# Will this change to a Trainium2 kernel pass its check?

The kernel runs 3 model parts in a row (nomic, lumina, bloom560) on the 8 cores of one Trainium2 chip. It is written with Tile and Bass and kept as a source tree under src/, which a build step joins into one file. The check builds it, runs it in the instruction-level simulator with the race detector on, and compares the outputs with a reference. The source before the change passes.

## The change

~~~diff
--- a/src/bloom/out.py
+++ b/src/bloom/out.py
@@ -1,5 +1,5 @@
 from src.common.exchange import parts_to_all, to_first
-from src.common.glu import two_halves
+from src.common.glu import copy_out, two_halves
 from src.common.mm import accumulate, strided
 from src.bloom.config import B, FT, KD
 from src.bloom.norm import norm, summed, vector
@@ -52,7 +52,7 @@
                       lambda cols: [t["b_wd"][:, m, cols] for m in range(FT)], t["b_parts"][0:B, :])
     return exchange.post("b_parts", to_first(lambda r: t["b_parts"][B * r:B * (r + 1), :], t["b_parts"][0:B, :]), [mark])
 def total(core, came):
-    t, v, pe = core.t, core.nc.vector, core.nc.tensor
+    t, pe = core.t, core.nc.tensor
     core.stream.need(pe, "b_bias")
     for m in (came, *came.own):
         m.wait(pe)
@@ -63,6 +63,6 @@
         for k in range(KD):
             for x in (t["b_xT"], t["b_xlow"]):
                 pe.matmul(strided(ps, k), lhsT=x[:, k, :], rhs=core.c["ident"][:, 64 * j:64 * (j + 1)], start=False, stop=False, skip_group_check=True)
-        core.pe.by(accumulate(core, ps, [(t["b_ones"][:, :], t["b_bias"][:, cols])], start=False)).wait(v)
-        core.dve.by(v.tensor_copy(t["b_out"][:, cols], ps))
+        done = core.pe.by(accumulate(core, ps, [(t["b_ones"][:, :], t["b_bias"][:, cols])], start=False))
+        core.stored.setdefault("b_out", []).append(copy_out(core, j, t["b_out"][:, cols], ps, done))
 
--- a/src/schedule.py
+++ b/src/schedule.py
@@ -16,11 +16,13 @@
     for m in (core.pe.mark(), core.dve.mark(), core.pool.mark(), *(c.mark() for name, c in core.counts.items() if name.endswith("_left"))):
         m.wait(act)
     end = fin.by(act.activation(core.t["done"][:, :], core.c["eps1e-05"][0:1, :], mybir.ActivationFunctionType.Copy))
-    stored = {"b_out": [core.dve.mark()], "n_y0": [core.counts["n_y0"].mark()], **core.stored}
+    stored = {"n_y0": [core.counts["n_y0"].mark()], **core.stored}
     for name, marks in stored.items():
         tensor = core.dram[name] if name in core.dram else core.t[name]
         for mark in marks:
             done.setdefault((mark.count.sem, mark.n), []).append(tensor[:, :])
+    for count in (core.act, core.dve):
+        done.setdefault((count.sem, count.n), [])
     others = [t[:] for t in core.arena.tensors if t is not core.t["b_out"]]
     done.setdefault((end.count.sem, end.n), []).extend([*others, core.banks.all[:, :]])
 def run(tc, ins, outs):
~~~

## Review

The diff replaces a vector copy in total of src/bloom/out.py by copy_out and moves the b_out marks into core.stored. Where in src are copy_out, core.stored and b_out defined, set and read?

~~~text
$ grep -rnE 'copy_out|stored|b_out|two_halves' src
src/bloom/flow.py:2:from src.bloom import out as b_out
src/bloom/flow.py:10:    b_out.prepare(core)
src/bloom/flow.py:18:    came = b_out.project(core, exchange)
src/bloom/flow.py:21:    yield from b_out.add(core, came)
src/bloom/flow.py:22:    yield from b_out.ffn(core)
src/bloom/flow.py:23:    b_out.split(core)
src/bloom/flow.py:25:    core.b_came = b_out.parts(core, exchange)
src/bloom/plan.py:49:    e.take("b_out", [B, D], BF16)
src/bloom/cache.py:2:from src.common.glu import copy_out
src/bloom/cache.py:20:    mark = copy_out(core, two % 4 == 1, out, ps, done)
src/bloom/out.py:2:from src.common.glu import two_halves
src/bloom/out.py:15:    mark = two_halves(core, core.side.next(), B, [t["b_mixT"][:, :]], lambda cols: [t["b_wo"][:, cols]], t["b_oparts"][0:B, :])
src/bloom/out.py:51:    mark = two_halves(core, core.side.next(), B, [t["b_hid"][:, m, :] for m in range(FT)],
src/bloom/out.py:67:        core.dve.by(v.tensor_copy(t["b_out"][:, cols], ps))
src/schedule.py:19:    stored = {"b_out": [core.dve.mark()], "n_y0": [core.counts["n_y0"].mark()], **core.stored}
src/schedule.py:20:    for name, marks in stored.items():
src/schedule.py:24:    others = [t[:] for t in core.arena.tensors if t is not core.t["b_out"]]
src/schedule.py:49:                nc.sync.dma_start(out=outs[2][:, :], in_=core.t["b_out"][:, :])
src/common/core.py:19:        self.stored = {}
src/common/glu.py:47:def two_halves(core, bank, rows, lhsT, weights, out, gate=None):
src/common/glu.py:63:def copy_out(core, on_act, out, ps, done):
src/nomic/ffn.py:1:from src.common.glu import copy_out, first_tiles, tile
src/nomic/ffn.py:40:        marks.append(copy_out(core, j, t["n_part_main"][:, HALF * j:HALF * (j + 1)], ps, done))
src/nomic/ffn.py:46:    return copy_out(core, j, core.t["n_part_rest"][REST:2 * REST, HALF * j:HALF * (j + 1)], ps[REST:2 * REST, :], done)
src/lumina/handover.py:2:from src.common.glu import copy_out
src/lumina/handover.py:19:        marks.append(copy_out(core, j == 0, t["l_xnT"][:, 0, ks, :], ps, done))
src/lumina/flow.py:5:from src.bloom import out as b_out
src/lumina/flow.py:97:    b_out.total(core, core.b_came)
src/lumina/finish.py:25:    core.stored.setdefault(f"l_y1{store}", []).append(exchange.post(f"l_y1{q}", moves, [mark], FAR, "l_y1"))
src/lumina/ffn.py:3:from src.common.glu import copy_out, first_tiles, tile, two_halves
src/lumina/ffn.py:72:    mark = two_halves(core, core.side.next(), NEXT, [t["l_hidb"][:, m, :] for m in range(EARLY)],
src/lumina/ffn.py:93:    mark = copy_out(core, True, t["l_part"][:, cols], ps, _down(core, core.l_units, slice(BLOCK, PAIR), cols, ps, between))
src/lumina/qkv.py:1:from src.common.glu import copy_out
src/lumina/qkv.py:28:    bank.give(copy_out(core, b % 2 or b > 3, t["l_V"][:, b, :, 0:64], ps.rearrange("p (h e) -> p h e", e=64), done))
~~~

The grep put copy_out at line 63 of src/common/glu.py, stored at lines 19 and 20 of src/schedule.py and the store of b_out at line 49. What does src/schedule.py do with the marks, the dictionary done and the final waits around these lines?

~~~text
$ cat -n src/schedule.py | sed -n '1,75p'
1	from concourse import mybir
2	from src.bloom import plan as b_plan
3	from src.common.arena import Region
4	from src.common.core import BF16, F32, Core
5	from src.common.exchange import Exchange
6	from src.common.layout import LOW, W
7	from src.common.stages import END, N_PREP
8	from src.lumina import flow as lumina
9	from src.lumina import plan as l_plan
10	from src.lumina.ffn import STORES
11	from src.nomic import flow as nomic
12	from src.nomic import plan as n_plan
13	from src.nomic.config import D, T
14	def finished(core, done):
15	    act, fin = core.nc.scalar, core.count("fin")
16	    for m in (core.pe.mark(), core.dve.mark(), core.pool.mark(), *(c.mark() for name, c in core.counts.items() if name.endswith("_left"))):
17	        m.wait(act)
18	    end = fin.by(act.activation(core.t["done"][:, :], core.c["eps1e-05"][0:1, :], mybir.ActivationFunctionType.Copy))
19	    stored = {"b_out": [core.dve.mark()], "n_y0": [core.counts["n_y0"].mark()], **core.stored}
20	    for name, marks in stored.items():
21	        tensor = core.dram[name] if name in core.dram else core.t[name]
22	        for mark in marks:
23	            done.setdefault((mark.count.sem, mark.n), []).append(tensor[:, :])
24	    others = [t[:] for t in core.arena.tensors if t is not core.t["b_out"]]
25	    done.setdefault((end.count.sem, end.n), []).extend([*others, core.banks.all[:, :]])
26	def run(tc, ins, outs):
27	    core = Core(tc, ins)
28	    nc = tc.nc
29	    core.dram["n_y0"] = nc.dram_tensor("n_y0", [T, D], BF16)
30	    for s, (_, n) in enumerate(STORES):
31	        core.dram[f"l_y1{s}"] = nc.dram_tensor(f"l_y1{s}", [1024, n], BF16)
32	    region = Region(core, LOW, W, (N_PREP, END))
33	    core.t["done"] = region.take("done", [1, 1], F32)
34	    region.take("zeros", [128, 512], BF16)
35	    n_plan.place(core)
36	    l_plan.place(core, region)
37	    b_plan.place(core)
38	    exchange, done = Exchange(core), {}
39	    with tc.tile_critical(name="layers", done=done):
40	        core.pid, core.front_pid = nc.sync.partition_id(), nc.scalar.partition_id()
41	        nomic.begin(core, region)
42	        lumina.layer(core, exchange, *nomic.layer(core, exchange))
43	        exchange.emit()
44	        finished(core, done)
45	    with tc.If(nc.partition_id() == 0):
46	        nc.sync.dma_start(out=outs[0][:, :], in_=core.dram["n_y0"][:, :], max_dma_last_dim=D)
47	        for s, (first, n) in enumerate(STORES):
48	            if s == len(STORES) - 1:
49	                nc.sync.dma_start(out=outs[2][:, :], in_=core.t["b_out"][:, :])
50	            nc.sync.dma_start(out=outs[1][:, first:first + n], in_=core.dram[f"l_y1{s}"][:, :])
~~~

The first grep put copy_out at line 63 of src/common/glu.py and two_halves at line 47. Which engine does copy_out use for each value of on_act, which count does it raise, and what does it wait for?

~~~text
$ cat -n src/common/glu.py | sed -n '40,75p'
40	                        early[k].wait(pe)
41	                    inst = accumulate(core, ps, [operands], start=k == 0, stop=k == len(rhs) - 1)
42	                done.append(core.pe.by(inst))
43	            at[i] += width
44	            if not any(i in later for *_, later in parts[n + 1:]):
45	                mark = _activate(core, slots[i], done, at[i], silu, tiles[i][2])
46	    return mark
47	def two_halves(core, bank, rows, lhsT, weights, out, gate=None):
48	    pe, v = core.nc.tensor, core.nc.vector
49	    ps = bank.take(pe)
50	    halves = [(ps[32 * j:32 * j + rows, :], weights(slice(512 * j, 512 * (j + 1)))) for j in range(2)]
51	    for k, a in enumerate(lhsT):
52	        for half, w in halves:
53	            accumulate(core, half, [(a, w[k])], start=k == 0, stop=k == len(lhsT) - 1)
54	    core.pe.by(core.last_matmul).wait(v)
55	    for j, (half, _) in enumerate(halves):
56	        cols = slice(512 * j, 512 * (j + 1))
57	        if gate is None:
58	            mark = core.dve.by(v.tensor_copy(out[:, cols], half))
59	        else:
60	            mark = core.dve.by(v.tensor_mul(out[:, cols], half, gate[32 * j:32 * j + rows, cols]))
61	    bank.give(mark)
62	    return mark
63	def copy_out(core, on_act, out, ps, done):
64	    if on_act:
65	        return core.on_act(out, ps, "Copy", (done,))
66	    done.wait(core.nc.vector)
67	    return core.dve.by(core.nc.vector.tensor_copy(out, ps))
~~~

The first grep put the changed copy at line 67 of src/bloom/out.py, within total as the diff shows. Which banks and waits does total use around the two halves, and what comes before it in the file?

~~~text
$ cat -n src/bloom/out.py | sed -n '18,68p'
18	    t, v = core.t, core.nc.vector
19	    bank, ps, done = summed(core, t["b_oparts"], came)
20	    yield
21	    done.wait(v)
22	    mark = core.dve.by(v.tensor_add(t["b_y"][:, :, :], ps, vector(core, "b_o")))
23	    bank.give(mark)
24	    mark.wait(v)
25	    core.dve.by(v.tensor_add(t["b_x"][:, :, :], t["b_x"][:, :, :], t["b_y"][:, :, :])).wait(v)
26	def split(core):
27	    t, v = core.t, core.nc.vector
28	    core.dve.by(v.tensor_copy(t["b_xT"][:, :, :], t["b_x"][:, :, :])).wait(v)
29	    core.dve.by(v.tensor_sub(t["b_xlow"][:, :, :], t["b_x"][:, :, :], t["b_xT"][:, :, :]))
30	def ffn(core):
31	    t, v, pe = core.t, core.nc.vector, core.nc.tensor
32	    x = t["b_x"]
33	    yield from norm(core, x, "g_m", "b_m")
34	    bank = core.side.next()
35	    ps = bank.take(pe)[:, 0:FT * B].rearrange("p (m b) -> p m b", b=B)
36	    core.stream.need(pe, "b_wu")
37	    core.h_ready.wait(pe)
38	    for m in range(FT):
39	        accumulate(core, ps[:, m, :], [(t["b_wu"][:, k, 128 * m:128 * (m + 1)], t["b_h"][:, k, :]) for k in range(KD)])
40	    done = core.pe.by(core.last_matmul)
41	    yield
42	    done.wait(v)
43	    bias = core.params.col("b_b_up", 0, FT).unsqueeze(2).to_broadcast([128, FT, B])
44	    mark = core.dve.by(v.tensor_add(t["b_pre"][:, :, :], ps, bias))
45	    bank.give(mark)
46	    core.hid_ready = core.on_act(t["b_hid"][:, :, :], t["b_pre"][:, :, :], "Gelu_apprx_tanh", (mark,))
47	def parts(core, exchange):
48	    t, pe = core.t, core.nc.tensor
49	    core.stream.need(pe, "b_wd")
50	    core.hid_ready.wait(pe)
51	    mark = two_halves(core, core.side.next(), B, [t["b_hid"][:, m, :] for m in range(FT)],
52	                      lambda cols: [t["b_wd"][:, m, cols] for m in range(FT)], t["b_parts"][0:B, :])
53	    return exchange.post("b_parts", to_first(lambda r: t["b_parts"][B * r:B * (r + 1), :], t["b_parts"][0:B, :]), [mark])
54	def total(core, came):
55	    t, v, pe = core.t, core.nc.vector, core.nc.tensor
56	    core.stream.need(pe, "b_bias")
57	    for m in (came, *came.own):
58	        m.wait(pe)
59	    for j in range(2):
60	        cols = slice(512 * j, 512 * (j + 1))
61	        ps = core.side.next().take(pe)[0:B, :]
62	        accumulate(core, ps, [(core.c["stack16"], t["b_parts"][:, cols])], stop=False)
63	        for k in range(KD):
64	            for x in (t["b_xT"], t["b_xlow"]):
65	                pe.matmul(strided(ps, k), lhsT=x[:, k, :], rhs=core.c["ident"][:, 64 * j:64 * (j + 1)], start=False, stop=False, skip_group_check=True)
66	        core.pe.by(accumulate(core, ps, [(t["b_ones"][:, :], t["b_bias"][:, cols])], start=False)).wait(v)
67	        core.dve.by(v.tensor_copy(t["b_out"][:, cols], ps))
~~~

Lines 63 to 67 of src/common/glu.py send half 1 to core.on_act and half 0 to the vector engine; total gives no bank back at lines 59 to 67. What are on_act and Count in src/common/core.py, where stored is set at line 19?

~~~text
$ cat -n src/common/core.py | sed -n '1,80p'
1	from concourse import mybir
2	from src.common.arena import Arena
3	from src.common.banks import Banks
4	from src.common.sems import Count
5	from src.common.stream import Stream
6	F32, BF16 = mybir.dt.float32, mybir.dt.bfloat16
7	class Core:
8	    def __init__(self, tc, ins):
9	        nc = self.nc = tc.nc
10	        self.tc, self.ins = tc, {name: tensor[:] for name, tensor in ins.items()}
11	        self.pe, self.act, self.dve = Count(tc, "pe"), Count(tc, "act"), Count(tc, "dve")
12	        self.arena = Arena(nc)
13	        self.banks = Banks(nc)
14	        self.pool = Count(tc, "pool")
15	        landed = {}
16	        self.stream, self.front = Stream(tc, nc.sync, "stream", 12, landed), Stream(tc, nc.scalar, "front", 12, landed)
17	        self.t, self.dram, self.counts, self.alu = {}, {}, {}, mybir.AluOpType
18	        self.gated = {}
19	        self.stored = {}
20	    def place(self, name, shape, dtype, offset, life):
21	        self.t[name] = self.arena.place(name, shape, dtype, offset, life)
22	        return self.t[name]
23	    def count(self, name):
24	        if name not in self.counts:
25	            self.counts[name] = Count(self.tc, name)
26	        return self.counts[name]
27	    def now(self):
28	        return [c.mark() for c in (self.pe, self.act, self.dve)]
29	    def mark_all(self, *engs):
30	        for m in self.now():
31	            for eng in engs:
32	                m.wait(eng)
33	    def warm(self, bank, n, columns=512):
34	        ps = bank.take(self.nc.tensor)
35	        self.zeros_ready.wait(self.nc.tensor)
36	        for _ in range(n):
37	            self.nc.tensor.matmul(ps[:, 0:columns], lhsT=self.t["zeros"][:, 0:128], rhs=self.t["zeros"][:, 0:columns], start=True, stop=True)
38	    def pin_table(self):
39	        self.nc.scalar.preload_act_table_set("natural_log_exp_and_others")
40	    def on_pool(self, inst):
41	        return self.pool.by(inst)
42	    def on_act(self, out, in_, func="Copy", after=(), **kw):
43	        for m in after:
44	            m.wait(self.nc.scalar)
45	        return self.act.by(self.nc.scalar.activation(out, in_, getattr(mybir.ActivationFunctionType, func), **kw))
~~~

Line 97 of src/lumina/flow.py calls b_out.total, as the first grep showed. What runs before and after that call?

~~~text
$ cat -n src/lumina/flow.py | sed -n '50,110p'
50	    l_qkv.value(core, vring, next(tiles))
51	    for f in maxima:
52	        f()
53	        core.warm(core.banks.slot[1], 2)
54	    turned.wait(pe)
55	    for m in far:
56	        m.wait(v)
57	    att.spread_pair("l_pair")
58	    att.take((0, 2), (4, 5, 6), 7)
59	    b_cache.values(core, core.now())
60	    att.open()
61	    core.act.mark().wait(pe)
62	    att.run()
63	    arrived, attended = l_att.send(core, exchange, att.scaled), core.now()
64	    x2 = l_out.project(core, arrived)
65	    projected = core.pe.mark()
66	    core.stream.quiet(*arrived)
67	    b_cache.up(core, attended)
68	    b_cache.down(core, [projected, y_came.left])
69	    marks = l_out.normalize(core, x2)
70	    came, next_came = l_out.share(core, exchange, marks)
71	    l_out.keep(core, arrived, x2)
72	    joined = l_out.join(core, came, next_came)
73	    b_att.prepare(core)
74	    core.stream.quiet(came, next_came)
75	    core.l_units.load(3, [projected])
76	    b_att.loads(core)
77	    b_cache.projections(core, [*core.now(), y_came.left])
78	    l_ffn.start(core)
79	    l_ffn.first(core, core.l_units, marks, came, next_came)
80	    x2_came = l_out.share_x2(core, exchange)
81	    joined.wait(pe)
82	    l_ffn.hidden(core, core.l_units, range(2, EARLY))
83	    parts_came = l_ffn.early(core, exchange, core.dve.mark())
84	    core.stream.quiet(parts_came)
85	    core.l_units.load(2)
86	    steps = bloom.layer(core, exchange, parts_came, x2_came)
87	    between = lambda: next(steps, None)
88	    hid = l_ffn.hidden(core, core.l_units, range(6, FT), between)
89	    hid.wait(pe)
90	    states, pieces = [], len(l_ffn.PIECES)
91	    for q in range(pieces):
92	        while len(states) < min(pieces, max(q + 2, 3)):
93	            states.append(l_ffn.sibling(core, exchange, len(states), between))
94	        l_fin.piece(core, exchange, *l_ffn.own(core, states[q], between))
95	    for _ in steps:
96	        pass
97	    b_out.total(core, core.b_came)
~~~

Lines 23 and 39 of src/schedule.py fill done and hand it to tile_critical. Which lines of lib/concourse take done?

~~~text
$ grep -rnE 'tile_critical|\bdone\b' lib/concourse
(library or docs, not printed)
~~~

The grep over lib/concourse pointed to lib/concourse/tile_rust.pyi, line 849, for tile_critical with done at line 854. What does the text there require of the keys, the tensors and the empty lists in done?

~~~text
$ cat -n lib/concourse/tile_rust.pyi | sed -n '846,924p'
(library or docs, not printed)
~~~

Lines 42 to 45 of src/common/core.py raise core.act after the after marks are waited for by nc.scalar; lines 14 to 18 of src/schedule.py wait on nc.scalar too. Where in src are Count, take, give, next, side and the marks defined and used?

~~~text
$ grep -rnE 'class (Count|Mark|Bank|Banks)|def (mark|by|wait|take|give|next|accumulate)\b|core\.side|\.sem\b|core\.act\.|\.gated|banks\.|give\(' src
src/bloom/norm.py:7:    pe, bank = core.nc.tensor, core.side.next()
src/bloom/norm.py:16:    bank = core.side.next()
src/bloom/norm.py:23:    bank.give(mark)
src/bloom/attention.py:40:    bank, small = core.side.next(), core.side.next()
src/bloom/attention.py:55:    bank.give(mark)
src/bloom/attention.py:56:    small.give(mark)
src/bloom/attention.py:68:    bank = core.side.next()
src/bloom/attention.py:75:    bank.give(turned)
src/bloom/attention.py:76:    bank = core.side.next()
src/bloom/attention.py:95:    bank.give(mark)
src/bloom/cache.py:14:    bank = banks.next()
src/bloom/cache.py:21:    bank.give(mark)
src/bloom/qkv.py:11:    bank.give(mark)
src/bloom/qkv.py:17:    bank = core.side.next()
src/bloom/qkv.py:28:    bank.give(mark)
src/bloom/out.py:15:    mark = two_halves(core, core.side.next(), B, [t["b_mixT"][:, :]], lambda cols: [t["b_wo"][:, cols]], t["b_oparts"][0:B, :])
src/bloom/out.py:23:    bank.give(mark)
src/bloom/out.py:34:    bank = core.side.next()
src/bloom/out.py:45:    bank.give(mark)
src/bloom/out.py:51:    mark = two_halves(core, core.side.next(), B, [t["b_hid"][:, m, :] for m in range(FT)],
src/bloom/out.py:61:        ps = core.side.next().take(pe)[0:B, :]
src/schedule.py:23:            done.setdefault((mark.count.sem, mark.n), []).append(tensor[:, :])
src/schedule.py:25:    done.setdefault((end.count.sem, end.n), []).extend([*others, core.banks.all[:, :]])
src/common/mm.py:1:def accumulate(core, out, pairs, start=True, stop=True, **kw):
src/common/params.py:34:        bank.give(self.ready)
src/common/arena.py:21:    def take(self, name, shape, dtype, life=None):
src/common/core.py:18:        self.gated = {}
src/common/banks.py:5:class Banks:
src/common/banks.py:15:            slot.give(*self.slot[b].owed, *self.slot[b + 1].owed)
src/common/banks.py:19:            self.slot[b].give(*slot.owed)
src/common/banks.py:20:            self.slot[b + 1].give(*slot.owed)
src/common/rope.py:49:            bank.give(squared)
src/common/rope.py:53:            bank.give(copied)
src/common/rope.py:61:        sq.give(summed)
src/common/rope.py:65:        bank.give(mark)
src/common/rope.py:81:        bank.give(both)
src/common/rope.py:82:        raw.give(both)
src/common/rope.py:92:            slot.give(mark)
src/common/rope.py:93:        part.give(mark)
src/common/attention.py:34:        self.wide = self.core.banks.wide(*firsts)
(145 lines in all)
~~~

Line 4 of src/common/core.py imports Count from src/common/sems.py, and the last grep was cut before it. Does a Count keep one semaphore and a rising n, and does a mark name both, as lines 23 to 25 of src/schedule.py and the new loop use them?

~~~text
$ cat -n src/common/sems.py | sed -n '1,60p'
1	class Mark:
2	    def __init__(self, count, n):
3	        self.count, self.n = count, n
4	    def wait(self, eng):
5	        self.count.wait(eng, self.n)
6	class Count:
7	    def __init__(self, tc, name):
8	        self.sem, self.n, self.passed = tc.alloc_semaphore(name), 0, {}
9	    def by(self, inst, step=1):
10	        inst.then_inc(self.sem, step)
11	        self.n += step
12	        return Mark(self, self.n)
13	    def mark(self):
14	        return Mark(self, self.n)
15	    def wait(self, eng, n):
16	        key = str(eng.engine)
17	        if n > self.passed.get(key, 0):
18	            eng.wait_ge(self.sem, n)
19	            self.passed[key] = n
20	class Slot:
21	    def __init__(self, view):
22	        self.view, self.owed = view, []
23	    def take(self, *engs):
24	        for mark in self.owed:
25	            for eng in engs:
26	                mark.wait(eng)
27	        return self.view
28	    def give(self, *marks):
29	        self.owed = list(marks)
30	class Ring:
31	    def __init__(self, slots):
32	        self.slots, self.turn = list(slots), 0
33	    def next(self):
34	        slot = self.slots[self.turn % len(self.slots)]
35	        self.turn += 1
36	        return slot
~~~

The stub at lines 849 to 855 of lib/concourse/tile_rust.pyi gives the type of done and no rule. Which lines in docs say what a key with an empty list means, what happens to a semaphore's last increment at the end of tile_critical, and how one tensor under two keys is treated?

~~~text
$ grep -rnE 'done=|`done`|done\[|same engine|in order on|left out of done|empty list' docs
(library or docs, not printed)
~~~

The grep pointed to docs/trainium-docs/programming-models/02-tile.md, lines 118 to 170: a tile listed in done under more than one key counts as finished once every such value is reached; sems.py keeps one semaphore per Count. What do these lines demand of listed final values, empty lists, tiles left out and readers after the section?

~~~text
$ cat -n docs/trainium-docs/programming-models/02-tile.md | sed -n '116,172p'
(library or docs, not printed)
~~~

Lines 139 to 168 of 02-tile.md showed that with done= whatever follows the section and depends on what the body did with a tile listed under two keys waits for both values, that a key may list no tiles, and that the body has to add exactly the largest listed value of each listed semaphore on every path. The bytes behind b_out (src/bloom/plan.py line 49) and src/common/banks.py were not opened, so earlier users of those bytes stay open. Does the changed kernel pass the check?

## Verdict

1. Change: total copies half 0 on the vector engine and half 1 on the scalar engine (copy_out, glu.py lines 63-67). The b_out marks move into core.stored.
2. Read of PSUM before its matmuls end: closed. Each half passes its own PE mark; on_act (core.py lines 42-45) waits on nc.scalar, glu.py line 66 on the vector engine.
3. Store of b_out (schedule.py line 49) before both halves land: before, one vector mark guarded it. Now b_out lies under a vector and a scalar key, and by the Tile page a tile listed in done under more than one key counts as finished once every such value is reached. Closed.
4. Listed counts: the new loop lists the final n of core.act and core.dve, and an empty list is legal. The end activation raises fin, not core.act. A Count keeps one semaphore and a rising n, and a Mark names its Count and one value of n (sems.py lines 1-19). Increments outside the section or in per-core arms were not searched for: open, likely harmless.
5. Blocking: the scalar engine now waits for PE in total; finished already waited there for the last PE mark (lines 16-17). What exchange.emit puts on that queue was not read; a cycle is unlikely.
6. Heaviest risk: half 1's bytes may have had an earlier user that vector order alone protected. The placement was not read, so this stays open; PE's wait for came likely orders it.
7. Nothing read makes a hazard fire: passes.

Forecast: passes.

## The check

~~~text
tile_stack_nomic_lumina_bloom560.py: 50 modules, 2401 lines
Relative error of output 0 in the simulator: 4.432e-03
Relative error of output 1 in the simulator: 5.046e-03
Relative error of output 2 in the simulator: 6.592e-03
1 passed
~~~

## What the pass rests on

The check passed with errors of 4.432e-03, 5.046e-03 and 6.592e-03, so two keys for b_out suffice in the run. Half 1 of b_out has its store ordered through the scalar mark in core.stored. What exact text do the changed lines of total in src/bloom/out.py now hold?

~~~text
$ cat -n src/bloom/out.py | sed -n '54,69p'
54	def total(core, came):
55	    t, pe = core.t, core.nc.tensor
56	    core.stream.need(pe, "b_bias")
57	    for m in (came, *came.own):
58	        m.wait(pe)
59	    for j in range(2):
60	        cols = slice(512 * j, 512 * (j + 1))
61	        ps = core.side.next().take(pe)[0:B, :]
62	        accumulate(core, ps, [(core.c["stack16"], t["b_parts"][:, cols])], stop=False)
63	        for k in range(KD):
64	            for x in (t["b_xT"], t["b_xlow"]):
65	                pe.matmul(strided(ps, k), lhsT=x[:, k, :], rhs=core.c["ident"][:, 64 * j:64 * (j + 1)], start=False, stop=False, skip_group_check=True)
66	        done = core.pe.by(accumulate(core, ps, [(t["b_ones"][:, :], t["b_bias"][:, cols])], start=False))
67	        core.stored.setdefault("b_out", []).append(copy_out(core, j, t["b_out"][:, cols], ps, done))
~~~

The diff puts both half marks in core.stored, and finished turns them into keys of done. Which names does the race detector raise in lib/concourse?

~~~text
$ grep -rnE 'class RaceCondition|class SemaphoreRace|RaceCondition\w*\(|potentially conflicting with' lib/concourse
(library or docs, not printed)
~~~

The read showed line 67 of src/bloom/out.py appending one mark per half, and the grep put RaceCondition at line 41 of race_detector.pyi in lib/concourse; where a DMA read is reported was not shown. Is the scalar mark under b_out what orders the store of line 49 of src/schedule.py after half 1?

The second mark in core.stored["b_out"], raised by the scalar engine for half 1, guards the store of b_out on the sync queue at line 49 of src/schedule.py. The patch keeps the first mark alone, which the vector engine raises for half 0. Both copies still run, and core.act stays listed with its final value and no tensor. The store then waits for half 0 alone, so its read of columns 512 to 1023 is unordered with the scalar engine's write, and the race detector should stop worker 1.

~~~diff
--- a/src/bloom/out.py
+++ b/src/bloom/out.py
@@ -64,5 +64,5 @@
             for x in (t["b_xT"], t["b_xlow"]):
                 pe.matmul(strided(ps, k), lhsT=x[:, k, :], rhs=core.c["ident"][:, 64 * j:64 * (j + 1)], start=False, stop=False, skip_group_check=True)
         done = core.pe.by(accumulate(core, ps, [(t["b_ones"][:, :], t["b_bias"][:, cols])], start=False))
-        core.stored.setdefault("b_out", []).append(copy_out(core, j, t["b_out"][:, cols], ps, done))
+        core.stored.setdefault("b_out", [copy_out(core, j, t["b_out"][:, cols], ps, done)])
 
~~~

Data race: the build should succeed, then worker 1 should raise a RaceCondition between the scalar engine's activation into b_out (half 1) and the sync queue's DMA read of b_out at src/schedule.py line 49.

~~~text
tile_stack_nomic_lumina_bloom560.py: 50 modules, 2401 lines
Relative error of output 0 in the simulator: 4.432e-03
Relative error of output 1 in the simulator: 5.046e-03
Relative error of output 2 in the simulator: 6.592e-03
1 passed
~~~

The run passed without the scalar mark under b_out, so that mark alone does not carry the order; the tiles under fin likely share bytes with b_out. Which lines of src/common/arena.py place tensors with alloc_sbuf_tensor_at, and under which names?

~~~text
$ grep -rnE . src/common/arena.py
1:from math import prod
2:from concourse import mybir
3:from src.common.layout import LOW
4:BASE, TOP = LOW, 229368
5:class Arena:
6:    def __init__(self, nc):
7:        assert nc.sbuf_base <= LOW, nc.sbuf_base
8:        self.nc, self.placed, self.tensors = nc, [], []
9:    def place(self, name, shape, dtype, offset, life):
10:        lo, hi = offset, offset + prod(shape[1:]) * mybir.dt.size(dtype)
11:        assert BASE <= lo and hi <= TOP, (name, lo, hi)
12:        first, last = life
13:        for other, lo2, hi2, first2, last2 in self.placed:
14:            assert hi <= lo2 or hi2 <= lo or last < first2 or last2 < first, f"{name} and {other} share bytes and stages"
15:        self.placed.append((name, lo, hi, first, last))
16:        self.tensors.append(self.nc.alloc_sbuf_tensor_at(name, shape, dtype, offset=offset))
17:        return self.tensors[-1]
18:class Region:
19:    def __init__(self, core, lo, hi, life):
20:        self.core, self.at, self.hi, self.life = core, lo, hi, life
21:    def take(self, name, shape, dtype, life=None):
22:        t = self.core.place(name, shape, dtype, self.at, life or self.life)
23:        self.at += -(-prod(shape[1:]) * mybir.dt.size(dtype) // 32) * 32
24:        assert self.at <= self.hi, f"{name} ends at {self.at}, the region at {self.hi}"
25:        return t
~~~

The first grep put b_out at line 49 of src/bloom/plan.py, in e. Which offset and which life does e have there, so that other tiles may lie on the same bytes?

~~~text
$ grep -rnE 'Region\(|e = |b_out' src/bloom/plan.py
7:    Region(core, KEYS, F1, (L_QKV, B_ATT)).take("b_KT", [128, B, PAST], BF16)
8:    Region(core, P, P + 16384, (L_ATT, B_ATT)).take("b_V", [128, B, 2, 256], BF16)
9:    Region(core, WO, WO + 18432, (N_FIN, N_FIN)).take("b_K", [128, B, 2, 256], BF16)
10:    Region(core, P_WORK, P_WORK + 6144, (L_FFN, END)).take("b_wqkv", [128, 3, KD, 128], BF16)
11:    a = Region(core, P_WORK + 9216, S, (L_FFN, END))
16:    Region(core, F1, WO, (L_FFN, END)).take("b_wd", [128, FT, D], BF16)
17:    c = Region(core, F2 + 6144 + 3072 + 6528, P, (L_FFN, END))
21:    s.life = (L_FFN, END)
23:    r.life = (N_PREP, END)
48:    e = Region(core, F2 + 6144, F2 + 15744, (B_FFN, END))
49:    e.take("b_out", [B, D], BF16)
~~~

Line 61 of src/bloom/out.py takes each half's bank from core.side, and a wait on it is made for PE alone. How many slots does core.side hold, and where is it set, so that it shows whether the halves have different banks?

~~~text
$ grep -rnE '\.side =|side\b.*Ring|Ring\(' src
src/common/banks.py:10:        return Ring([self.slot[b] for b in numbers])
src/common/banks.py:12:        ring = Ring([Slot(self.pair(b)) for b in firsts])
src/common/rope.py:13:        self.raw = Ring(Slot(region.take(f"rope_raw{i}", [128, width], BF16)) for i in range(3))
src/common/rope.py:14:        self.part = Ring(Slot(region.take(f"rope_part{i}", [128, 2, width], BF16)) for i in range(2))
src/common/rope.py:17:            self.square = Ring(Slot(region.take(f"rope_sq{i}", [128, width], BF16)) for i in range(2))
src/common/rope.py:18:            self.inv = Ring(Slot((region.take(f"rope_ln{i}", [128, width], F32), region.take(f"rope_inv{i}", [128, width], BF16))) for i in range(2))
src/common/attention.py:26:        self.probs = Ring(Slot(region.take(f"att_p{i}", [128, unit], BF16)) for i in range(7))
src/nomic/ffn.py:19:    silu = Ring(Slot(t["n_silu"][:, i, :]) for i in range(2))
src/lumina/fold.py:11:        self.ring = Ring(Slot(core.t["l_fold"][:, i, :, :]) for i in range(2))
src/lumina/ffn.py:12:        self.kept = Ring(Slot(t[f"l_kept{i}"]) for i in range(2))
src/lumina/ffn.py:13:        self.ring = Ring(Slot(t[f"l_unit{i}"]) for i in range(10))
src/lumina/ffn.py:37:    core.l_silu = Ring(Slot(t["l_silu"][:, i, :]) for i in range(2))
src/lumina/ffn.py:39:    core.l_down, core.side = core.banks.ring(0, 1, 4, 5), core.banks.ring(2, 3)
~~~

The greps showed e placed at F2 + 6144 with a life from B_FFN to END, so b_out likely has byte sharers listed under fin; that sharing itself was not shown. core.side holds banks 2 and 3 (src/lumina/ffn.py line 39), so the halves use different banks. Does the scalar engine's wait on the PE mark of half 1 order its read?

In copy_out the after mark of half 1 makes the scalar engine wait for PE's last matmul into that half's bank before it reads the bank. The patch gives half 1 the scalar engine's own last mark instead of PE's, so PE still raises its count and half 0 is unchanged. No other wait on PE stands between in total, so the activation reads the bank unordered with the matmuls, and the race detector should report PSUM accessed by both engines.

~~~diff
--- a/src/bloom/out.py
+++ b/src/bloom/out.py
@@ -64,5 +64,5 @@
             for x in (t["b_xT"], t["b_xlow"]):
                 pe.matmul(strided(ps, k), lhsT=x[:, k, :], rhs=core.c["ident"][:, 64 * j:64 * (j + 1)], start=False, stop=False, skip_group_check=True)
         done = core.pe.by(accumulate(core, ps, [(t["b_ones"][:, :], t["b_bias"][:, cols])], start=False))
-        core.stored.setdefault("b_out", []).append(copy_out(core, j, t["b_out"][:, cols], ps, done))
+        core.stored.setdefault("b_out", []).append(copy_out(core, j, t["b_out"][:, cols], ps, core.act.mark() if j else done))
 
~~~

Data race: the build should succeed, then the run should end in a RaceCondition between the scalar engine's activation that reads half 1's PSUM bank and a PE matmul of total that writes it.

~~~text
tile_stack_nomic_lumina_bloom560.py: 50 modules, 2401 lines
E   concourse.bass_interp.WorkerRaceCondition: Worker process crashed during simulation: 3 (exit code 1), 4 (exit code 1), 5 (exit code 1)
E   Worker 3 raised bass_rust.PsumBankConflict: PSUM bank conflict (core 2): PE WRITE(psum_all) and the earlier Activation READ(psum_all) both use PSUM bank 3, partitions 0-31, and nothing orders them: the earlier instruction is Activation instruction #314 and engine PE is only synchronized with Activation instructions through #312. Two engines may not access one 2048-byte PSUM bank within the same 32-partition quadrant at the same time, reads included and whether or not their bytes overlap (here partitions 0-15 on Activation and 0-15 on PE): the bank is one single-ported RAM per partition and the hardware does not arbitrate. On trn2 the NEFF runs to completion and NRT reports TRAINIUM_NC_ERROR_TYPE_PSUM_COLLISION (NRT_EXEC_COMPLETED_WITH_ERR, code 1004), a colliding read can return corrupted data and a colliding Activation or DVE write is mostly dropped; measured for every pairing of a PE write, an Activation read or write and a DVE read or write in one block, clean across quadrants and across banks. Order the two with a semaphore wait, or put them on different banks. (neuron-cc's s
E   Prior Instruction I-4871 : ACT Activation wait:S[act]>=296 out=[dt.bfloat16@timed_kernel/b_out_237_set+512:[[1024, 16], [1, 512]]] in=[dt.float32@psum_all_set+1536:[[4096, 16], [1, 512]], 0, 1, 0] func=ActivationFunctionType.Copy  update:S[act]++1 layer=timed_kernel
E   Current Instruction I-4852 :  PE Matmult out=[dt.float32@psum_all_set+1536:[[4096, 16], [1, 512]]] in=[dt.bfloat16@timed_kernel/b_parts_211_set+512:[[1024, 128], [1, 512]], dt.bfloat16@timed_kernel/const_bf16_272_set+480:[[496, 128], [1, 16]]] start_tensor_calc=True stop_tensor_calc=False tile_size=(128, 32) tile_position=(0, 0)  layer=timed_kernel
E   Prior READ AP: PhysicalAccessPattern(ap=[[4096, 16], [1, 512]], offset=1536, dtype=dt.float32, dynamic_ap_info=None, memref='psum_all', memsetref='psum_all_set', shape_register=None, bass_ap=None)
E   Current WRITE AP: PhysicalAccessPattern(ap=[[4096, 16], [1, 512]], offset=1536, dtype=dt.float32, dynamic_ap_info=None, memref='psum_all', memsetref='psum_all_set', shape_register=None, bass_ap=None)
E   Prior Instruction Traceback:
E     File "test_sim_stack_nomic_lumina_bloom560.py", line 1161, in test_tile_stack_nomic_lumina_bloom560
E       _rtest()
E     File "test_sim_stack_nomic_lumina_bloom560.py", line 867, in test_tile_stack_nomic_lumina_bloom560
E       _ret = tile_stack_nomic_lumina_bloom560_kernel(tc, ins, outs)
E     File "src/main.py:8, in tile_stack_nomic_lumina_bloom560_kernel
E       schedule__run(tc, ins, outs)
E     File "src/schedule.py:44, in schedule__run
E       lumina_flow__layer(core, exchange, *nomic_flow__layer(core, exchange))
E     File "src/lumina/flow.py:97, in lumina_flow__layer
E       bloom_out__total(core, core.b_came)
E     File "src/bloom/out.py:67, in bloom_out__total
E       core.stored.setdefault("b_out", []).append(common_glu__copy_out(core, j, t["b_out"][:, cols], ps, core.act.mark() if j else done))
E     File "src/common/glu.py:65, in common_glu__copy_out
E       return core.on_act(out, ps, "Copy", (done,))
E     File "src/common/core.py:45, in on_act
E       return self.act.by(self.nc.scalar.activation(out, in_, getattr(common_core__mybir.ActivationFunctionType, func), **kw))
E   Current Instruction Traceback:
E     File "test_sim_stack_nomic_lumina_bloom560.py", line 1161, in test_tile_stack_nomic_lumina_bloom560
E       _rtest()
E     File "test_sim_stack_nomic_lumina_bloom560.py", line 867, in test_tile_stack_nomic_lumina_bloom560
E       _ret = tile_stack_nomic_lumina_bloom560_kernel(tc, ins, outs)
E     File "src/main.py:8, in tile_stack_nomic_lumina_bloom560_kernel
E       schedule__run(tc, ins, outs)
E     File "src/schedule.py:44, in schedule__run
E       lumina_flow__layer(core, exchange, *nomic_flow__layer(core, exchange))
E     File "src/lumina/flow.py:97, in lumina_flow__layer
E       bloom_out__total(core, core.b_came)
E     File "src/bloom/out.py:62, in bloom_out__total
E       common_mm__accumulate(core, ps, [(core.c["stack16"], t["b_parts"][:, cols])], stop=False)
E     File "src/common/mm.py:4, in common_mm__accumulate
E       inst = core.nc.tensor.matmul(out, lhsT=lhsT, rhs=rhs, start=start and i == 0, stop=stop and i == last, **kw)
E   (The other workers' errors are in this exception's `raised`, and on stderr.)
1 failed
~~~

## Why

In `total` (src/bloom/out.py), `copy_out` (src/common/glu.py) sends half 1 of `b_out` to the scalar engine, and `on_act` makes that engine wait for the PE mark of that half before it reads the PSUM bank. The second try replaced that mark by the last mark of `core.act`: the activation waited for `act` at 296, and worker 3 raised `PsumBankConflict` on bank 3 against a PE matmul from line 62.

The first try slipped in holding that without the scalar mark the `b_out` store waits for half 0 alone: the check passed without it, and the runs do not isolate what orders the store.

In these runs, the versions in which each half's copy waited for that half's own PE mark passed, and the one whose half 1 copy did not failed.

Read before the verdict: src/schedule.py:1-75, src/common/glu.py:40-75, src/bloom/out.py:18-68, src/common/core.py:1-80, src/lumina/flow.py:50-110, lib/concourse/tile_rust.pyi:846-924, src/common/sems.py:1-60, docs/trainium-docs/programming-models/02-tile.md:116-172.
